# Will this change to a Trainium2 kernel pass its check?

The kernel runs 3 model parts in a row (gptneo, difft, gpt2xl) on the 8 cores of one Trainium2 chip. It is written with Tile and Bass and kept as a source tree under src/, which a build step joins into one file. The check builds it, runs it in the instruction-level simulator with the race detector on, and compares the outputs with a reference. The source before the change passes.

## The change

~~~diff
--- a/src/common/exchange.py
+++ b/src/common/exchange.py
@@ -1,7 +1,6 @@
 from contextlib import contextmanager
 from src.common.types import GROUPS
-RING = 8
-IN_FLIGHT = 2
+STEPS, SENDS = 8, 14
 class Exchange:
     def __init__(self, mesh, name, tiles):
         self.mesh, self.name, self.tiles, self.waited, self.arrived, self.got = mesh, name, tiles, False, {}, {}
@@ -14,7 +13,6 @@
         mesh.first = False
     def _send(self, piece, send, **pattern):
         mesh, tile = self.mesh, self.tiles[piece]
-        mesh.retire()
         arrived = mesh.ctx.tc.alloc_semaphore(f"got_{self.name}_{piece}", fresh=True)
         slot = mesh.slot()
         local = mesh.sent[slot]
@@ -25,7 +23,7 @@
         self.waited, self.arrived[piece] = True, (arrived, go.ins.remote_sem_inc())
         self.got[piece] = self.arrived[piece]
         mesh.counts[slot] += go.ins.local_sem_inc()
-        mesh.flying.append((mesh.phase, f"{self.name}_{piece}", slot, mesh.counts[slot], send))
+        mesh.flying.append((mesh.phase, f"{self.name}_{piece}", local, mesh.counts[slot], send))
     def scatter(self, piece, send):
         self._send(piece, send, rearrange="R p S f -> S p R f")
     def gather(self, piece, send):
@@ -36,18 +34,19 @@
             self.mesh.await_(engine, f"{self.name}_{piece}", sem, count, tile)
 class Mesh:
     def __init__(self, ctx):
-        self.ctx, self.first, self.count, self.phase, self.flying, self.owed = ctx, True, 0, 0, [], []
+        self.ctx, self.first, self.count, self.phase, self.flying = ctx, True, 0, 0, []
         self.signals, self.signalled = 0, ctx.tc.alloc_semaphore("signalled")
-        self.ring = [ctx.tc.alloc_semaphore(f"step_{i}") for i in range(RING)]
-        self.sent, self.counts, self.sends = [ctx.tc.alloc_semaphore(f"sent_{i}") for i in range(RING)], [0] * RING, 0
+        self.ring = [ctx.tc.alloc_semaphore(f"step_{i}") for i in range(STEPS)]
+        self.sent, self.counts, self.sends = [ctx.tc.alloc_semaphore(f"sent_{i}") for i in range(SENDS)], [0] * SENDS, 0
     def _step(self):
         self.count += 1
-        return self.ring[self.count % RING]
+        return self.ring[self.count % STEPS]
     def slot(self):
         self.sends += 1
-        while any(f[2] == self.sends % RING for f in self.flying):
-            self.retire(len(self.flying) - 1)
-        return self.sends % RING
+        slot = self.sends % SENDS
+        while any(f[2] is self.sent[slot] for f in self.flying):
+            self.retire(1)
+        return slot
     @contextmanager
     def section(self, name, tensors):
         step = self._step()
@@ -59,18 +58,17 @@
         with self.ctx.tc.tile_critical(name=f"wait_{name}", done={(step, 1): [tensor]}):
             engine.clobber_nop([engine.lower_ap(tensor)])
             engine.wait_ge(sem, count).then_inc(step, 1)
-    def retire(self, keep=IN_FLIGHT):
-        while self.flying and (len(self.flying) > keep or self.flying[0][0] < self.phase):
-            _, name, slot, count, send = self.flying.pop(0)
-            self.await_(self.ctx.nc.gpsimd, f"sent_{name}", self.sent[slot], count, send)
+    def retire(self, count):
+        for _, name, sem, total, send in self.flying[:count]:
+            self.await_(self.ctx.nc.gpsimd, f"sent_{name}", sem, total, send)
+        del self.flying[:count]
     def next_phase(self):
-        self.retire(len(self.flying))
+        self.retire(sum(f[0] < self.phase for f in self.flying))
         self.phase += 1
     def close(self):
-        self.retire(0)
+        self.retire(len(self.flying))
         with self.section("close", []):
-            for sem, count in (*self.owed, (self.signalled, self.signals)):
-                self.ctx.nc.gpsimd.wait_ge(sem, count)
+            self.ctx.nc.gpsimd.wait_ge(self.signalled, self.signals)
     def open(self, name, tiles):
         return Exchange(self, name.replace(".", "_"), tiles)
 
--- a/src/common/order.py
+++ b/src/common/order.py
@@ -21,4 +21,6 @@
         if next(stage, None) is None:
             return
         yield True
+def lazily(make):
+    yield from make()
 
--- a/src/common/rank0.py
+++ b/src/common/rank0.py
@@ -19,6 +19,6 @@
             rank, target, engines = route(arm)
             for recv, rows in blocks:
                 nc.gpsimd.remote_dma(recv[rank, :, :], rows, arrived, local, pid=target.pnc, routing_id=target.rid, dma_engine_mask=engines)
-    mesh.owed.append((local, ENGINES * len(blocks)))
+    mesh.flying += [(mesh.phase, f"{name}_{n}", local, ENGINES * len(blocks), rows) for n, (_, rows) in enumerate(blocks)]
     return arrived, CORES * ENGINES * len(blocks)
 
--- a/src/difft/config.py
+++ b/src/difft/config.py
@@ -9,7 +9,7 @@
     return OWN * len(CHUNKS[c])
 def first_slot(c):
     return OWN if c == "a" else 0
-_AT = {"a": dict(rd0="d.fa", h01="g.db", o1="d.fa", dn1="d.qb", mid1="d.fa", h0="g.ub", qkv="g.ub", att="g.db", o="g.db", mid="g.db", up="d.fa", dn="d.fa", fin="d.qb", out="x.a", out1="end"),
+_AT = {"a": dict(rd0="d.fa", h01="g.db", o1="d.fa", dn1="d.qb", mid1="d.fa", h0="g.ub", qkv="g.ub", att="g.db", o="g.db", mid="g.db", up="d.fa", dn="d.fa", fin="d.qb", out="d.qb", out1="d.ab"),
        "b": dict(rd0="d.ub", h01="d.qb", o1="x.a", dn1="x.f", mid1="d.ub", h0="d.fa", qkv="d.qb", att="d.qb", o="d.ab", mid="x.a", up="d.ub", dn="d.db", fin="x.f", out="end", out1="end")}
 def _per_chunk(name, size, first, last):
     return {f"d.{name}.{c}": (size(c), _AT[c].get(first, first), _AT[c].get(last, last)) for c in CHUNKS}
--- a/src/difft/qkv.py
+++ b/src/difft/qkv.py
@@ -30,15 +30,22 @@
         for j in range(len(CHUNKS[c])):
             out = rows[:, k0:k1, j * 128 : (j + 1) * 128].rearrange("p k (r i) -> p r k i", r=8)
             (nc.vector.tensor_copy if (j + p) % 2 else nc.scalar.copy)(out=out, in_=view[:, :, :, j * OWN : (j + 1) * OWN])
+    turned = []
+    def turn_last():
+        j, g, heads = turned.pop()
+        view = turn(ctx, [heads[:, h, :] for h in range(4)], 128, E)
+        evac(ctx, qT[:, :, j * 128 : (j + 1) * 128], view[:, 0:2, :], scale=SCALE)
+        evac(ctx, a["d.kT"][:, :, g * 128 : (g + 1) * 128], view[:, 2:4, :])
     for j, g in enumerate(CHUNKS[c]):
         def done(col, bank):
             if col:
                 evac(ctx, a["d.v"][:, g, :], bank)
-                return
-            turned = rotate(ctx, g, bank)
-            view = turn(ctx, [turned[:, h, :] for h in range(4)], 128, E)
-            evac(ctx, qT[:, :, j * 128 : (j + 1) * 128], view[:, 0:2, :], scale=SCALE)
-            evac(ctx, a["d.kT"][:, :, g * 128 : (g + 1) * 128], view[:, 2:4, :])
-        yield from tokens_still(ctx, lambda k: rows[:, k, j * 128 : (j + 1) * 128], 128, range(KD), [(0, 2 * VE, "mm"), (2 * VE, VE, "at")],
-                     lambda k, col: ctx.dw["qkv"](k)[:, col : col + (VE if col else 2 * VE)], done)
+            else:
+                turned.append((j, g, rotate(ctx, g, bank)))
+        for n, _ in enumerate(tokens_still(ctx, lambda k: rows[:, k, j * 128 : (j + 1) * 128], 128, range(KD), [(0, 2 * VE, "mm"), (2 * VE, VE, "at")],
+                                           lambda k, col: ctx.dw["qkv"](k)[:, col : col + (VE if col else 2 * VE)], done)):
+            if n == 0 and j:
+                turn_last()
+            yield True
+    turn_last()
 
--- a/src/gpt2xl/config.py
+++ b/src/gpt2xl/config.py
@@ -8,7 +8,7 @@
 SLOTS = KD * OWN
 BUFFERS = {
     "x.wqkv": (KD * 3 * QKV * 2, "d.qb", "x.a"),
-    "x.wo": (2 * D * 2, "d.qb", "x.a"),
+    "x.wo": (2 * D * 2, "d.ab", "x.a"),
     "x.wup": (KD * HID * 2, "d.ub", "x.f"),
     "x.wdn": (KF * D * 2, "d.ub", "x.f"),
     "x.cols": (91 * 4, "g.qa", "end"),
@@ -37,7 +37,7 @@
     "x.rd": (8 * SLOTS * 2, "d.db", "end"),
     "x.y": (SLOTS * 2, "end", "end"),
     "x.rows": (D * 2, "end", "end"),
-    "x.all": (8 * D * 2, "end", "end"),
+    "x.all": (8 * D * 2, "x.f", "end"),
 }
 EXCHANGES = {
     "x.h0": ("tokens", "x.hs", "x.h", KD, OWN, 1),
--- a/src/gpt2xl/ffn.py
+++ b/src/gpt2xl/ffn.py
@@ -18,16 +18,18 @@
 def down(ctx):
     w, hid, rows = ctx.xw["dn"], ctx.arena["x.hid"], dict(blocks(HID))
     yield from partial(ctx, "x.d", range(KF), lambda k, d, n: w(k)[:, d * 128 : d * 128 + n], lambda k: hid[0 : rows[k], k, :])
+def open_rows(ctx):
+    every = ctx.arena.new("x.all", [OWN, 8, D], BF16)
+    ctx.ex["x.all"] = ctx.mesh.open("x.all", [every])
 def finish(ctx):
     a, nc, n = ctx.arena, ctx.nc, OWN
-    y, rows, every = a.new("x.y", [128, KD, n], BF16), a.new("x.rows", [n, D], BF16), a.new("x.all", [n, 8, D], BF16)
-    exchange = ctx.mesh.open("x.all", [every])
+    y, rows, every = a.new("x.y", [128, KD, n], BF16), a.new("x.rows", [n, D], BF16), a["x.all"]
     yield from ctx.ex["x.d"].sums(y)
     nc.vector.tensor_add(out=y[:], in0=y[:], in1=a["x.x1"][:])
     for d0, d1 in ((0, 8), (8, 12)):
         evac(ctx, rows[:, d0 * 128 : d1 * 128].rearrange("p (b r) -> p b r", r=128), turn(ctx, [y[:, d, :] for d in range(d0, d1)], 128, n))
     evac(ctx, rows[:, 1536:D], turn(ctx, [y[0:64, 12, :]], 64, n)[:, 0, :])
-    exchange.gather(0, rows[:])
-    exchange.wait(nc.sync, 0)
+    ctx.ex["x.all"].gather(0, rows[:])
+    ctx.ex["x.all"].wait(nc.sync, 0)
     nc.sync.dma_start(out=ctx.outs[2].rearrange("(r j) d -> j r d", j=n), in_=every[:, 0:OWNERS, :])
 
--- a/src/gpt2xl/load.py
+++ b/src/gpt2xl/load.py
@@ -10,8 +10,6 @@
     ctx.xw = w
     w["qkv"] = Panels(ctx, "x.wqkv", D, 3 * QKV, 7, BF16)
     w["qkv"].load(ctx.stream, [(slice(j * QKV, (j + 1) * QKV), ins[f"gpt2xl_w_{n}"][:, ctx.mine(192, QKV)]) for j, n in enumerate(("q", "k", "v"))])
-    w["o"] = Panels(ctx, "x.wo", QKV, D, 2, BF16)
-    w["o"].load(ctx.stream, [(slice(0, D), ins["gpt2xl_w_o"][ctx.mine(192, QKV), :])])
 def weights2(ctx):
     w = ctx.xw
     w["up"] = Panels(ctx, "x.wup", D, HID, 7, BF16)
@@ -42,8 +40,12 @@
     for n, raw in enumerate(ctx.x_raw):
         for pair in range(2):
             bank = turn(ctx, [raw[:, j, 2 * pair : 2 * pair + 2, :].rearrange("p h e -> p (h e)") for j in range(STAGE)], 128, 128)
-            evac(ctx, kT[:, pair, n * STAGE : (n + 1) * STAGE, 0:PAST], bank, on="act")
+            evac(ctx, kT[:, pair, n * STAGE : (n + 1) * STAGE, 0:PAST], bank, on="dve" if pair else "act")
         yield True
+def weights_o(ctx):
+    w, ins = ctx.xw, ctx.ins
+    w["o"] = Panels(ctx, "x.wo", QKV, D, 2, BF16)
+    w["o"].load(ctx.stream, [(slice(0, D), ins["gpt2xl_w_o"][ctx.mine(192, QKV), :])])
 def values(ctx):
     ctx.xv = []
     for b in range(0, B, STAGE):
--- a/src/gptneo/config.py
+++ b/src/gptneo/config.py
@@ -7,8 +7,8 @@
     return 128 * len(CHUNKS[c])
 def slots(c):
     return OWN * len(CHUNKS[c])
-_AT = {"a": dict(mid1="g.ob", sum="g.fa", o1="g.ob", dn1="g.ub", qkv="g.qa", att="g.qb", o="g.qb", mid="g.qb", up="g.fa", dn="g.fa", fin="g.ub", out="x.a", out1="end"),
-       "b": dict(mid1="g.fa", sum="g.db", o1="g.fa", dn1="d.fa", qkv="g.qb", att="g.ob", o="g.ob", mid="g.fa", up="g.ub", dn="g.db", fin="d.fa", out="x.a", out1="end")}
+_AT = {"a": dict(mid1="g.ob", sum="g.fa", o1="g.ob", dn1="g.ub", qkv="g.qa", att="g.qb", o="g.qb", mid="g.qb", up="g.fa", dn="g.fa", fin="g.ub", out="g.ub", out1="g.db"),
+       "b": dict(mid1="g.fa", sum="g.db", o1="g.fa", dn1="d.fa", qkv="g.qb", att="g.ob", o="g.ob", mid="g.fa", up="g.ub", dn="g.db", fin="d.fa", out="d.qb", out1="d.ab")}
 def _per_chunk(name, size, first, last):
     return {f"g.{name}.{c}": (size(c), _AT[c].get(first, first), _AT[c].get(last, last)) for c in CHUNKS}
 BUFFERS = {
--- a/src/schedule.py
+++ b/src/schedule.py
@@ -1,5 +1,5 @@
 from src.common import consts, output
-from src.common.order import chain, part, run, weave
+from src.common.order import chain, lazily, part, run, weave
 from src.common.output import Output, token_tiles
 from src.common.shared import open_exchange
 from src.difft import attn as d_attn, config as d_config, ffn as d_ffn, finish as d_finish, load as d_load, oproj as d_oproj, qkv as d_qkv
@@ -10,9 +10,12 @@
     consts.make(c)
     g_load.columns(c)
     g_qkv.layer_norm(c)
-    run(g_load.weights1(c))
+    weights = g_load.weights1(c)
+    run(part(weights, 4))
     g_load.more_columns(c)
     d_load.small(c)
+    c.stream.gate(c.ex["g.h0.a"].exchange.got[1])
+    run(weights)
     x_load.small(c)
     c.stream.gate(c.ex["g.h0.b"].exchange.got[1])
     run(g_load.weights2(c), g_load.weights_up(c))
@@ -36,44 +39,50 @@
     d_load.weights1(c)
     weave(chain(g_ffn.up(c, "a"), g_ffn.down(c, "a")), (g_oproj.middle(c, "b"), 9, 2.5), (g_finish.sums(c, "a"), 27, 4))
 def g_ub(c):
-    weave(g_ffn.up(c, "b"), (g_finish.finish(c, "a"), 4, 1), (d_qkv.qkv(c, "a"), 11, 1.2))
+    y = Output(c, 0, "g.nat.a", g_config.slots("a"), g_config.D)
+    weave(g_ffn.up(c, "b"), (chain(g_finish.finish(c, "a"), y.turn(c.arena["g.y.a"], y.width)), 4, 1), (d_qkv.qkv(c, "a"), 11, 1.2))
     c.stream.gate(c.ex["d.h0.a"].exchange.got[1])
     d_load.weights2(c)
+    sent = output.send(c, "y0a", [y])
+    c.stores = [("y0a", [y], sent, [token_tiles(c, 0, g_config.CHUNKS["a"], g_config.OWN)])]
 def g_db(c):
     x_load.raw_keys(c)
     weave(g_ffn.down(c, "b"), (chain(d_attn.attention(c, "a"), d_oproj.project(c, "a")), 1, 0.9), (d_oproj.middle(c, "a"), 13, 1), (g_finish.sums(c, "b"), 12, 3))
+    output.store(c, *c.stores.pop())
 def d_fa(c):
     weave(chain(d_ffn.up(c, "a"), d_ffn.down(c, "a")), (g_finish.finish(c, "b"), 1, 2))
 def d_qb(c):
     c.stream.gate(c.ex["d.h0.b"].exchange.got[1])
     x_load.weights1(c)
     main = chain(d_qkv.qkv(c, "b"), x_load.keys(c), x_qkv.qkv(c))
-    weave(main, (chain(d_finish.finish(c, "a"), x_qkv.first_norm(c)), 6, 1), (d_attn.attention(c, "b"), 5, 2))
+    y0, y1 = Output(c, 0, "g.nat.b", g_config.slots("b"), g_config.D), Output(c, 1, "d.nat.a", d_config.slots("a"), d_config.D)
+    first = chain(d_finish.finish(c, "a"), x_qkv.first_norm(c), y0.turn(c.arena["g.y.b"], y0.width), lazily(lambda: y1.turn(c.arena["d.y.a"], y1.width)))
+    weave(main, (first, 6, 1), (d_attn.attention(c, "b"), 5, 2))
+    sent = output.send(c, "y0b", [y0, y1])
+    c.stores.append(("y0b", [y0, y1], sent, [token_tiles(c, 0, g_config.CHUNKS["b"], g_config.OWN), token_tiles(c, 1, d_config.CHUNKS["a"], d_config.OWN)]))
 def d_ab(c):
+    x_load.weights_o(c)
     x_load.values(c)
     run(d_oproj.project(c, "b"))
 def x_a(c):
-    c.out = [Output(c, 0, f"g.nat.{k}", g_config.slots(k), g_config.D) for k in "ab"] + [Output(c, 1, "d.nat.a", d_config.slots("a"), d_config.D)]
-    turns = [o.turn(c.arena[y], o.width) for o, y in zip(c.out, ("g.y.a", "g.y.b", "d.y.a"))]
-    weave(chain(x_attn.attention(c), x_oproj.project(c)), (d_oproj.middle(c, "b"), 4, 2), (chain(*turns), 1, 1))
+    output.store(c, *c.stores.pop())
+    weave(chain(x_attn.attention(c), x_oproj.project(c)), (d_oproj.middle(c, "b"), 4, 2))
 def d_ub(c):
-    c.out_sent = output.send(c, "first", c.out)
     c.stream.gate(c.ex["d.h1.b"].exchange.got[1])
     x_load.weights2(c)
     x_load.weights3(c)
     weave(d_ffn.up(c, "b"), (x_oproj.middle(c), 3, 2))
 def d_db(c):
-    tiles = [token_tiles(c, 0, g_config.CHUNKS[k], g_config.OWN) for k in "ab"] + [token_tiles(c, 1, d_config.CHUNKS["a"], d_config.OWN)]
-    output.store(c, "first", c.out, c.out_sent, tiles)
     run(d_ffn.down(c, "b"))
 def x_f(c):
+    x_ffn.open_rows(c)
     weave(chain(x_ffn.up(c), x_ffn.down(c)), (d_finish.finish(c, "b"), 8, 4))
 def end(c):
     y1 = Output(c, 1, "d.nat.b", d_config.slots("b"), d_config.D)
     run(y1.turn(c.arena["d.y.b"], y1.width))
-    sent = output.send(c, "last", [y1])
+    sent = output.send(c, "y1b", [y1])
     run(x_ffn.finish(c))
-    output.store(c, "last", [y1], sent, [token_tiles(c, 1, d_config.CHUNKS["b"], d_config.OWN)])
+    output.store(c, "y1b", [y1], sent, [token_tiles(c, 1, d_config.CHUNKS["b"], d_config.OWN)])
 PHASES = [
     ("load", ("g.h0.a", "g.h0.b"), lambda c: start(c)),
     ("g.qa", (), lambda c: g_qa(c)),
~~~

## Review

The diff moves phases in src/difft/config.py: for chunk a, out goes from x.a to d.qb and out1 from end to d.ab. In src/difft/qkv.py it delays the turn of each token block until the next block has begun, and the last block's turn until after the loop. Which d buffers take these names, and what sizes and phases do they carry?

~~~text
$ cat -n src/difft/config.py | sed -n '1,64p'
1	T, D, HID, E, VE = 512, 1536, 512, 96, 192
2	KD, KF = D // 128, HID // 128
3	EPS, SCALE, OUT_SCALE, LAM0 = 1e-5, 0.102062073, 0.4, 0.6
4	CHUNKS = {"a": (0,), "b": (1, 2, 3)}
5	OWN = 16
6	def tokens(c):
7	    return 128 * len(CHUNKS[c])
8	def slots(c):
9	    return OWN * len(CHUNKS[c])
10	def first_slot(c):
11	    return OWN if c == "a" else 0
12	_AT = {"a": dict(rd0="d.fa", h01="g.db", o1="d.fa", dn1="d.qb", mid1="d.fa", h0="g.ub", qkv="g.ub", att="g.db", o="g.db", mid="g.db", up="d.fa", dn="d.fa", fin="d.qb", out="x.a", out1="end"),
13	       "b": dict(rd0="d.ub", h01="d.qb", o1="x.a", dn1="x.f", mid1="d.ub", h0="d.fa", qkv="d.qb", att="d.qb", o="d.ab", mid="x.a", up="d.ub", dn="d.db", fin="x.f", out="end", out1="end")}
14	def _per_chunk(name, size, first, last):
15	    return {f"d.{name}.{c}": (size(c), _AT[c].get(first, first), _AT[c].get(last, last)) for c in CHUNKS}
16	BUFFERS = {
17	    "d.wqkv": (KD * 576 * 2, "g.fa", "d.qb"),
18	    "d.wo": (2 * D * 2, "g.fa", "d.ab"),
19	    "d.wgu": (KD * 2 * HID * 2, "g.ub", "d.ub"),
20	    "d.wdn": (KF * D * 2, "g.ub", "d.db"),
21	    "d.cols": (24 * 4, "g.qa", "x.a"),
22	    "d.cols.rows": (256, "load", "g.qa"),
23	    "d.raw": (768 + 384, "load", "g.qa"),
24	    "d.trig": (4 * 2 * 48 * 2, "load", "d.qb"),
25	    "d.gh": (VE * 4, "g.qa", "d.ab"),
26	    "d.cut": (4, "g.qa", "d.ab"),
27	    "d.kT": (2 * T * 2, "g.ub", "d.ab"),
28	    "d.v": (4 * VE * 2, "g.ub", "d.ab"),
29	    **_per_chunk("h0s", lambda c: KD * slots(c) * 2, "h0", "h01"),
30	    **_per_chunk("h0", lambda c: KD * tokens(c) * 2, "h0", "qkv"),
31	    **_per_chunk("h0n", lambda c: KD * tokens(c) * 2, "qkv", "qkv"),
32	    **_per_chunk("qT", lambda c: 2 * tokens(c) * 2, "qkv", "att"),
33	    **_per_chunk("mixT", lambda c: 2 * tokens(c) * 2, "att", "o"),
34	    **_per_chunk("so", lambda c: KD * tokens(c) * 2, "o", "o1"),
35	    **_per_chunk("ro", lambda c: KD * tokens(c) * 2, "o", "mid"),
36	    **_per_chunk("yo", lambda c: KD * slots(c) * 2, "mid", "mid"),
37	    **_per_chunk("x1", lambda c: KD * slots(c) * 4, "mid", "fin"),
38	    **_per_chunk("hs", lambda c: KD * slots(c) * 2, "mid", "mid1"),
39	    **_per_chunk("hag", lambda c: KD * tokens(c) * 2, "mid", "up"),
40	    **_per_chunk("hid", lambda c: KF * tokens(c) * 2, "up", "dn"),
41	    **_per_chunk("sd", lambda c: KD * tokens(c) * 2, "rd0", "dn1"),
42	    **_per_chunk("rd", lambda c: KD * tokens(c) * 2, "rd0", "fin"),
43	    **_per_chunk("y", lambda c: KD * slots(c) * 2, "fin", "end"),
44	    **_per_chunk("nat", lambda c: D * 2, "out", "out1"),
45	}
46	EXCHANGES = {}
47	for _c in CHUNKS:
48	    EXCHANGES[f"d.h0.{_c}"] = ("tokens", f"d.h0s.{_c}", f"d.h0.{_c}", KD, slots(_c), 2)
49	    EXCHANGES[f"d.o.{_c}"] = ("sums", f"d.so.{_c}", f"d.ro.{_c}", KD, slots(_c), 2)
50	    EXCHANGES[f"d.h1.{_c}"] = ("tokens", f"d.hs.{_c}", f"d.hag.{_c}", KD, slots(_c), 2)
51	    EXCHANGES[f"d.d.{_c}"] = ("sums", f"d.sd.{_c}", f"d.rd.{_c}", KD, slots(_c), 2)
52	_ALL = ("core_a", "core_b", "hbm")
53	SHARDS = {
54	    **{f"difft_w_{n}": (None, _ALL) for n in ("q", "k", "v", "mgate", "mup")},
55	    "difft_w_o": (_ALL, None),
56	    "difft_w_mdown": (_ALL, None),
57	}
~~~

d.qT.b spans d.qb to d.qb, d.kT and d.v span g.ub to d.ab, and d.y.a begins in d.qb; d.nat.a would span d.qb to d.ab. Phase d_qb weaves d_attn.attention of chunk b with the qkv whose turns the diff delays. What do the numbers given to weave in src/common/order.py mean, and when does each side advance?

~~~text
$ cat -n src/common/order.py | sed -n '1,24p'
1	def run(*stages):
2	    for stage in stages:
3	        for _ in stage:
4	            pass
5	def weave(main, *sides):
6	    due = [float(start) for _, start, _ in sides]
7	    open_ = [True] * len(sides)
8	    for unit, _ in enumerate(main, 1):
9	        for n, (stage, _, every) in enumerate(sides):
10	            while open_[n] and unit >= due[n]:
11	                open_[n] = next(stage, None) is not None
12	                due[n] += every
13	    for n, (stage, _, _) in enumerate(sides):
14	        if open_[n]:
15	            run(stage)
16	def chain(*stages):
17	    for stage in stages:
18	        yield from stage
19	def part(stage, units):
20	    for _ in range(units):
21	        if next(stage, None) is None:
22	            return
23	        yield True
~~~

In weave (order.py lines 5 to 15) the first number is the main unit at which a side is first drawn, the second the spacing of its later draws. The diff's d_qb hunk weaves d_attn.attention of chunk b against the delayed turns in src/difft/qkv.py. Which slices of qT, kT and v does the attention read first?

~~~text
$ cat -n src/difft/attn.py | sed -n '1,64p'
1	from src.common.evac import evac
2	from src.common.norm import rsqrt_of
3	from src.common.softmax import add_mask, exp_rows, pipeline
4	from src.common.transpose import turn
5	from src.common.types import ACTF, ALU, BF16
6	from src.difft.config import CHUNKS, E, EPS, OUT_SCALE, VE, tokens
7	def attention(ctx, c):
8	    nc, a = ctx.nc, ctx.arena
9	    kT, v, qT = a["d.kT"], a["d.v"], a[f"d.qT.{c}"]
10	    mixT = a.new(f"d.mixT.{c}", [E, 2, tokens(c)], BF16)
11	    probs, turned, mixed = {}, {}, {}
12	    def scores(u):
13	        n, g = u
14	        keys, maps = g + 1, []
15	        for m in range(2):
16	            s = ctx.mm("at")
17	            nc.tensor.matmul(s[:, 0 : keys * 128], lhsT=qT[:, m, n * 128 : (n + 1) * 128], rhs=kT[:, m, 0 : keys * 128], start=True, stop=False)
18	            add_mask(ctx, s[:, g * 128 : keys * 128], a["c.causal"], True)
19	            maps.append(exp_rows(ctx, s[:, 0 : keys * 128]))
20	        (e0, inv0), (e1, inv1) = maps
21	        nc.vector.tensor_scalar(out=e1, in0=e1, scalar1=inv1, scalar2=a["d.cut"][:], op0=ALU.mult, op1=ALU.mult)
22	        nc.vector.scalar_tensor_tensor(out=e0, in0=e0, scalar=inv0, in1=e1, op0=ALU.mult, op1=ALU.subtract)
23	        probs[u] = e0
24	    def turn_probs(u):
25	        keys = u[1] + 1
26	        turned[u] = ctx.work.tile([128, 4, 128], BF16, name="pT", tag="pT")
27	        evac(ctx, turned[u][:, 0:keys, :], turn(ctx, [probs[u][:, j * 128 : (j + 1) * 128] for j in range(keys)], 128, 128))
28	    def mix(u):
29	        keys, m = u[1] + 1, ctx.mm()[:, 0:VE]
30	        for j in range(keys):
31	            nc.tensor.matmul(m, lhsT=turned[u][:, j, :], rhs=v[:, j, :], start=j == 0, stop=j == keys - 1)
32	        sq, total = ctx.work.tile([128, VE], BF16, name="mix_sq", tag="mix_sq", bufs=1), ctx.tiny("mix_ss")
33	        nc.scalar.activation(out=sq[:], in_=m, func=ACTF.Square, accum_out=total[:])
34	        r = rsqrt_of(ctx, total[:], VE, EPS)
35	        nc.vector.tensor_scalar_mul(out=r, in0=r, scalar1=OUT_SCALE)
36	        mixed[u] = ctx.work.tile([128, 2, E], BF16, name="mixn", tag="mixn")
37	        nc.vector.scalar_tensor_tensor(out=mixed[u][:].rearrange("p h e -> p (h e)"), in0=m, scalar=r, in1=a["d.gh"][:], op0=ALU.mult, op1=ALU.mult)
38	    def turn_mix(u):
39	        evac(ctx, mixT[:, :, u[0] * 128 : (u[0] + 1) * 128], turn(ctx, [mixed[u][:, h, :] for h in range(2)], 128, E))
40	    yield from pipeline(list(enumerate(CHUNKS[c])), (scores, 0), (turn_probs, 2), (mix, 3), (turn_mix, 5))
~~~

weave draws from a side once the main unit reaches its start, then once per step; attn.py line 17 reads qT block n and kT blocks 0 to g, line 31 reads v. For chunk b in d_qb, start is 5 and step 2. Which units does qkv yield before its token blocks, and what does the old code do at line 30 onward?

~~~text
$ cat -n src/difft/qkv.py | sed -n '1,46p'
1	from src.common.evac import evac
2	from src.common.matmul import tokens_still
3	from src.common.transpose import turn
4	from src.common.types import ALU, BF16, F32
5	from src.difft.config import CHUNKS, E, KD, OWN, SCALE, T, VE, tokens
6	def rotate(ctx, g, bank):
7	    nc, trig = ctx.nc, ctx.arena["d.trig"]
8	    view = bank.rearrange("p (h two a) -> p h two a", h=4, two=2)
9	    cos = trig[:, 0, g, :].unsqueeze(1).unsqueeze(1).broadcast_to([128, 4, 2, 48])
10	    sin = trig[:, 1, g, :].unsqueeze(1).broadcast_to([128, 4, 48])
11	    by_cos = ctx.sums.tile([128, 4, 2, 48], F32, name="by_cos", tag="centred")
12	    by_sin = ctx.sums.tile([128, 4, 2, 48], F32, name="by_sin", tag="scaled")
13	    out = ctx.work.tile([128, 4, 2, 48], BF16, name="turned", tag="turned")
14	    nc.vector.tensor_tensor(out=by_cos[:], in0=view, in1=cos, op=ALU.mult)
15	    nc.vector.tensor_tensor(out=by_sin[:, :, 0, :], in0=view[:, :, 1, :], in1=sin, op=ALU.mult)
16	    nc.vector.tensor_tensor(out=by_sin[:, :, 1, :], in0=view[:, :, 0, :], in1=sin, op=ALU.mult)
17	    nc.vector.tensor_tensor(out=out[:, :, 0, :], in0=by_cos[:, :, 0, :], in1=by_sin[:, :, 0, :], op=ALU.subtract)
18	    nc.vector.tensor_tensor(out=out[:, :, 1, :], in0=by_cos[:, :, 1, :], in1=by_sin[:, :, 1, :], op=ALU.add)
19	    return out[:].rearrange("p h two a -> p h (two a)")
20	def qkv(ctx, c):
21	    a, nc = ctx.arena, ctx.nc
22	    if c == "a":
23	        a.new("d.kT", [E, 2, T], BF16)
24	        a.new("d.v", [128, 4, VE], BF16)
25	    qT = a.new(f"d.qT.{c}", [E, 2, tokens(c)], BF16)
26	    rows = a.new(f"d.h0n.{c}", [128, KD, tokens(c)], BF16)
27	    h0 = ctx.ex[f"d.h0.{c}"]
28	    for p in range(h0.pieces):
29	        (k0, k1), view = h0.span(p), h0.received(p)
30	        for j in range(len(CHUNKS[c])):
31	            out = rows[:, k0:k1, j * 128 : (j + 1) * 128].rearrange("p k (r i) -> p r k i", r=8)
32	            (nc.vector.tensor_copy if (j + p) % 2 else nc.scalar.copy)(out=out, in_=view[:, :, :, j * OWN : (j + 1) * OWN])
33	    for j, g in enumerate(CHUNKS[c]):
34	        def done(col, bank):
35	            if col:
36	                evac(ctx, a["d.v"][:, g, :], bank)
37	                return
38	            turned = rotate(ctx, g, bank)
39	            view = turn(ctx, [turned[:, h, :] for h in range(4)], 128, E)
40	            evac(ctx, qT[:, :, j * 128 : (j + 1) * 128], view[:, 0:2, :], scale=SCALE)
41	            evac(ctx, a["d.kT"][:, :, g * 128 : (g + 1) * 128], view[:, 2:4, :])
42	        yield from tokens_still(ctx, lambda k: rows[:, k, j * 128 : (j + 1) * 128], 128, range(KD), [(0, 2 * VE, "mm"), (2 * VE, VE, "at")],
43	                     lambda k, col: ctx.dw["qkv"](k)[:, col : col + (VE if col else 2 * VE)], done)
~~~

qkv yields no unit before its token blocks: its yields all come from line 42. attn.py line 18 and qkv in the diff depend on helpers; the diff's tokens_still hunk counts its yields with n. How many units does tokens_still yield for one token block, and at which of them does it call done for each column range?

~~~text
$ cat -n src/common/matmul.py | sed -n '1,50p'
1	UNIT = 8
2	def weights_still(ctx, outs, ks, weight, moving, n, done, kind="mm", lead=0, pieces=1, unit=UNIT):
3	    count, ks = 0, list(ks)
4	    cut = len(ks) // pieces
5	    groups = [outs[:lead]] * bool(lead) + [[o] for o in outs[lead:]]
6	    for group in groups:
7	        banks = [ctx.mm(kind) for _ in group]
8	        for piece in range(pieces if len(group) > 1 else 1):
9	            part = ks[piece * cut : (piece + 1) * cut] if len(group) > 1 else ks
10	            for (m, rows), bank in zip(group, banks):
11	                for k in part:
12	                    ctx.nc.tensor.matmul(bank[0:rows, 0:n], lhsT=weight(k, m), rhs=moving(k), start=k == ks[0], stop=k == ks[-1])
13	                    count += 1
14	                    if k != ks[-1] and count % unit == 0:
15	                        yield True
16	                if part[-1] == ks[-1]:
17	                    done(m, bank[0:rows, 0:n])
18	                    if count % unit == 0:
19	                        yield True
20	def tokens_still(ctx, tokens, rows, ks, cols, weight, done):
21	    banks = {c: ctx.mm(kind) for c, _, kind in cols}
22	    for i, k in enumerate(ks):
23	        for c, width, _ in cols:
24	            ctx.nc.tensor.matmul(banks[c][0:rows, 0:width], lhsT=tokens(k), rhs=weight(k, c), start=i == 0, stop=i == len(ks) - 1)
25	        if i % 4 == 3 and i < len(ks) - 1:
26	            yield True
27	    for c, width, _ in cols:
28	        done(c, banks[c][0:rows, 0:width])
29	    yield True
~~~

With KD 12, matmul.py lines 22 to 29 yield at i 3, i 7 and the end: three units a block, nine for chunk b. The new last turn runs after unit 9, while draws fall at units 5, 7 and 9. Where does pipeline, imported in attn.py line 3, yield?

~~~text
$ grep -rnE 'def pipeline|def exp_rows|def add_mask|yield|for step|for tick' src/common/softmax.py
3:def exp_rows(ctx, scores, name="exps", width=512):
13:def add_mask(ctx, scores, mask, stop):
15:def pipeline(units, *phases):
21:        yield True
~~~

The grep shows a single yield in pipeline, softmax.py lines 15 to 21, but not what runs before it, so that remains open. Does one draw run scores for exactly one new unit, so that the third draw, at main unit 9, reaches scores of index 2 with g 3?

~~~text
$ cat -n src/common/softmax.py | sed -n '1,24p'
1	from src.common.rsqrt import use_ln_exp
2	from src.common.types import ACTF, ALU, AXIS, BF16
3	def exp_rows(ctx, scores, name="exps", width=512):
4	    nc, (rows, n) = ctx.nc, scores.shape
5	    top, total = ctx.tiny("row_max"), ctx.tiny("row_sum")
6	    nc.vector.tensor_reduce(out=top[0:rows, :], in_=scores, axis=AXIS.X, op=ALU.max, negate=True)
7	    use_ln_exp(ctx)
8	    e = ctx.work.tile([128, width], BF16, name=name, tag=name, bufs=4)
9	    nc.scalar.activation(out=e[0:rows, 0:n], in_=scores, func=ACTF.Exp, bias=top[0:rows, :], scale=1.0, accum_out=total[0:rows, :])
10	    inv = ctx.tiny("row_inv")
11	    nc.vector.reciprocal(out=inv[0:rows, :], in_=total[0:rows, :])
12	    return e[0:rows, 0:n], inv[0:rows, :]
13	def add_mask(ctx, scores, mask, stop):
14	    ctx.nc.tensor.matmul(scores, lhsT=ctx.arena["c.ident"][:], rhs=mask[:], start=False, stop=stop)
15	def pipeline(units, *phases):
16	    last = max(lag for _, lag in phases)
17	    for t in range(len(units) + last):
18	        for phase, lag in reversed(phases):
19	            if 0 <= t - lag < len(units):
20	                phase(units[t - lag])
21	        yield True
~~~

In softmax.py lines 17 to 21 one draw runs each phase on at most one unit. attn.py line 9 takes qT and kT through the arena, and qkv.py line 25 makes qT with a.new. Where in src/common is the arena that places these tiles?

~~~text
$ grep -rnE 'class Arena|def new|def place|def __getitem__|tile_critical|\.release\(|arena\.|memset' src/common
src/common/output.py:8:        self.rows = ctx.arena.new(name, [n, width], BF16)
src/common/arena.py:29:class Arena:
src/common/arena.py:33:    def new(self, name, shape, dtype):
src/common/arena.py:49:    def __getitem__(self, name):
src/common/stream.py:12:        with tc.tile_critical(name=f"load_{self.next}", done={(sem, 16 * len(pieces)): [tile[:]]}):
src/common/stream.py:25:            self.tiles.append(ctx.arena.piece(name, at, [part, n, cols], dtype))
src/common/shared.py:6:    return [ctx.arena.piece(name, p * size, [128, *shape], BF16) for p in range(pieces)]
src/common/consts.py:5:    nc.gpsimd.memset(ident[:], 1.0)
src/common/consts.py:8:    nc.gpsimd.memset(causal[:], 0.0)
src/common/consts.py:11:    nc.gpsimd.memset(far[:], 0.0)
src/common/consts.py:14:    nc.vector.memset(ones[:], 1.0)
src/common/consts.py:15:    nc.vector.memset(pool.new("c.eps", [128, 1], F32)[:], ctx.eps)
src/common/consts.py:17:    nc.vector.memset(ones16[:], 1.0)
src/common/vectors.py:7:        stage = self.stage = ctx.arena.new(f"{name}.rows", [128, 128], BF16)
src/common/vectors.py:9:            nc.gpsimd.memset(stage[:], 0.0)
src/common/vectors.py:24:        self.tile = ctx.arena.new(self.name, [128, rows], F32)
src/common/exchange.py:54:        with self.ctx.tc.tile_critical(name=name, done={(step, 1): tensors}):
src/common/exchange.py:59:        with self.ctx.tc.tile_critical(name=f"wait_{name}", done={(step, 1): [tensor]}):
~~~

pipeline lines 17 to 21 run scores on one unit per draw, so the draw at unit 9 runs scores of (2, 3), ahead of the last turn_last; the grep puts class Arena at arena.py line 29. Does the arena clear or track the bytes of d.qT.b and d.kT, or do they hold what stood there before?

~~~text
$ cat -n src/common/arena.py | sed -n '1,66p'
1	import random
2	from src.common.types import size_of
3	LINE = 64
4	def _place(names, spans):
5	    placed, offsets = [], {}
6	    for name in names:
7	        size, lo, hi = spans[name]
8	        spot = 0
9	        for start, end in sorted((o, o + n) for o, n, a, b in placed if a <= hi and lo <= b):
10	            if spot + size <= start:
11	                break
12	            spot = max(spot, end)
13	        placed.append((spot, size, lo, hi))
14	        offsets[name] = spot
15	    return offsets, max(o + n for o, n, _, _ in placed)
16	def pack(buffers, order, tries=60):
17	    at, spans = {s: n for n, s in enumerate(order)}, {}
18	    for name, (size, first, last) in buffers.items():
19	        spans[name] = (-(-size // LINE) * LINE, at[first], at[last])
20	        assert at[first] <= at[last], name
21	    need = max(sum(n for n, lo, hi in spans.values() if lo <= s <= hi) for s in range(len(order)))
22	    draw, names = random.Random(1), sorted(spans, key=lambda b: (-spans[b][0], b))
23	    best = _place(names, spans)
24	    for _ in range(tries):
25	        if best[1] > need:
26	            noise = {b: spans[b][0] * (spans[b][2] - spans[b][1] + 1) ** draw.uniform(0, 1) * draw.uniform(0.5, 1.5) for b in names}
27	            best = min(best, _place(sorted(names, key=lambda b: -noise[b]), spans), key=lambda r: r[1])
28	    return best
29	class Arena:
30	    def __init__(self, pool, buffers, order):
31	        self.pool, self.buffers, self.tiles = pool, buffers, {}
32	        self.offsets, self.used = pack(buffers, order)
33	    def new(self, name, shape, dtype):
34	        free = size_of(dtype)
35	        for n in shape[1:]:
36	            free *= n
37	        assert free <= self.buffers[name][0], (name, free, self.buffers[name])
38	        assert name not in self.tiles, name
39	        self.tiles[name] = self.pool.tile(list(shape), dtype, name=name.replace(".", "_"), offset=self.offsets[name])
40	        return self.tiles[name]
41	    def piece(self, name, at, shape, dtype):
42	        free = size_of(dtype)
43	        for n in shape[1:]:
44	            free *= n
45	        assert at + free <= self.buffers[name][0], (name, at, free)
46	        key = f"{name}.{at}"
47	        self.tiles[key] = self.pool.tile(list(shape), dtype, name=key.replace(".", "_"), offset=self.offsets[name] + at)
48	        return self.tiles[key]
49	    def __getitem__(self, name):
50	        return self.tiles[name]
~~~

Arena.new and Arena.piece make tiles at offsets and clear no bytes. The read of kT at attn.py line 17 would come in program order ahead of the write in turn_last. Does a library that Tile or the simulator uses reject such a read while building?

~~~text
$ grep -rnE '[Uu]ninit|[Uu]nwritten|before (it is|being|any) writ|never written|not written|read.before.writ|poison' lib/concourse
(library or docs, not printed)
~~~

arena.py lines 33 to 40 only make pool tiles at offsets and write nothing, so qT block 2 keeps older bytes. For the build question, the grep pointed to timeline_sim.py lines 176 and 287, a check switch. Does the build stage hold any line that raises on an uninitialized read?

~~~text
$ grep -rnE '[Uu]ninitiali[sz]ed.{0,40}(read|SBUF|PSUM|memory|raise)|check_uninitialized_reads|reads? (of )?(uninit|unwritten)|no (prior )?writer' lib/concourse
(library or docs, not printed)
~~~

Where an uninitialized read raises remains open. The diff also removes owed and IN_FLIGHT and changes the arguments of retire in exchange.py, which could leave a caller broken or a count unmet. Which lines of src call retire, use owed, flying, slot or next_phase, and would any call site outside the diff fail?

~~~text
$ grep -rnE 'retire\(|owed|flying|\.slot\(|next_phase|IN_FLIGHT|RING|out_sent|c\.out\b|ctx\.out\b|c\.stores' src
src/schedule.py:56:    c.out = [Output(c, 0, f"g.nat.{k}", g_config.slots(k), g_config.D) for k in "ab"] + [Output(c, 1, "d.nat.a", d_config.slots("a"), d_config.D)]
src/schedule.py:57:    turns = [o.turn(c.arena[y], o.width) for o, y in zip(c.out, ("g.y.a", "g.y.b", "d.y.a"))]
src/schedule.py:60:    c.out_sent = output.send(c, "first", c.out)
src/schedule.py:67:    output.store(c, "first", c.out, c.out_sent, tiles)
src/schedule.py:101:            ctx.mesh.next_phase()
src/common/rank0.py:22:    mesh.owed.append((local, ENGINES * len(blocks)))
src/common/stream.py:2:RING = 16
src/common/stream.py:5:        self.ctx, self.sems, self.next = ctx, [ctx.tc.alloc_semaphore(f"stream_{i}") for i in range(RING)], 0
src/common/stream.py:10:        tc, sem = self.ctx.tc, self.sems[self.next % RING]
src/common/exchange.py:3:RING = 8
src/common/exchange.py:4:IN_FLIGHT = 2
src/common/exchange.py:17:        mesh.retire()
src/common/exchange.py:19:        slot = mesh.slot()
src/common/exchange.py:28:        mesh.flying.append((mesh.phase, f"{self.name}_{piece}", slot, mesh.counts[slot], send))
src/common/exchange.py:39:        self.ctx, self.first, self.count, self.phase, self.flying, self.owed = ctx, True, 0, 0, [], []
src/common/exchange.py:41:        self.ring = [ctx.tc.alloc_semaphore(f"step_{i}") for i in range(RING)]
src/common/exchange.py:42:        self.sent, self.counts, self.sends = [ctx.tc.alloc_semaphore(f"sent_{i}") for i in range(RING)], [0] * RING, 0
src/common/exchange.py:45:        return self.ring[self.count % RING]
src/common/exchange.py:48:        while any(f[2] == self.sends % RING for f in self.flying):
src/common/exchange.py:49:            self.retire(len(self.flying) - 1)
src/common/exchange.py:50:        return self.sends % RING
src/common/exchange.py:62:    def retire(self, keep=IN_FLIGHT):
src/common/exchange.py:63:        while self.flying and (len(self.flying) > keep or self.flying[0][0] < self.phase):
src/common/exchange.py:64:            _, name, slot, count, send = self.flying.pop(0)
src/common/exchange.py:66:    def next_phase(self):
src/common/exchange.py:67:        self.retire(len(self.flying))
src/common/exchange.py:70:        self.retire(0)
src/common/exchange.py:72:            for sem, count in (*self.owed, (self.signalled, self.signals)):
~~~

The grep in src answers the call-site question: next_phase is called at schedule.py line 101, and each retire and owed use outside that sits in the hunks. The other grep shows the uninitialized-read switch in simulator files, at bass_interp_rust.pyi lines 453 and 1131; no build raise was shown. Does the changed kernel fail by a bad read, as attn.py line 17 against the last turn_last suggests?

## Verdict

1. In src/difft/qkv.py the old done (lines 34 to 41) wrote qT block j and kT block g before the block's last yield. The change writes them in turn_last, at the first unit of the next block, or, for the last block, after its last yield.
2. matmul.py lines 22 to 29 yield at i 3, i 7 and the end (KD 12), so chunk b's three blocks are main units 1 to 9. The turns now fall before the yield of unit 4, before the yield of unit 7, and after unit 9.
3. d_qb weaves d_attn.attention of b with start 5 and step 2; order.py lines 8 to 12 draw at units 5, 7 and 9. pipeline (softmax.py lines 17 to 21) runs scores of index 0, 1 and 2 there.
4. Draws 5 and 7 are safe. Draw 9 runs scores of (2, 3): attn.py line 17 reads qT columns 256 to 383 and kT columns 0 to 511. The old order wrote them before unit 9; now the weave resumes main only after that draw, so the write follows the read in program order. Tile likely orders the later write after the read, which does not help.
5. arena.py lines 33 to 40 write nothing, so the bytes are unwritten or another tensor's.
6. Still open: the new lifetimes in the memory plan, the 14 send slots with rank0's flying entries, and the moved x.wo load. No line read makes them fire; step 4 weighs most: bad read.

Forecast: bad read.

## The check

~~~text
tile_stack_gptneo_difft_gpt2xl.py: 39 modules, 1419 lines
E   concourse.bass_interp.WorkerFailure: Worker process crashed during simulation: 1 (exit code 1), 2 (exit code 1), 3 (exit code 1), 4 (exit code 1), 5 (exit code 1), 6 (exit code 1), 7 (exit code 1), 8 (exit code 1)
E   Worker 1 raised RuntimeError: Attempt to read data for sbuf tensor d_qT_b_3843 (id: 250) accessed memory that's potentially conflicting with
E     - d_h0n_a_1857 (debug: Some(OpDebugInfo(OpDebugInfoData { op_name: None, tensorizer_id: None, filename: Some("tile_stack_gptneo_difft_gpt2xl.py"), lineno: Some(51), bass_funcname: Some("common_arena__Arena.new"), kernel_name: Some("test_tile_stack_gptneo_difft_gpt2xl:timed_kernel"), 
E    [len(self.mem_ids) = 381]
E   caused by RuntimeError: in instruction I-11317: OpDebugInfo(OpDebugInfoData { op_name: None, tensorizer_id: None, filename: Some("tile_stack_gptneo_difft_gpt2xl.py"), lineno: Some(564), bass_funcname: Some("difft_attn__attention.<locals>.scores"), kernel_name: Some("test_tile_stack_gptneo_difft_gpt2xl:timed_kernel"), 
E   (The other workers' errors are in this exception's `raised`, and on stderr.)
1 failed
~~~

## Finding the cause

The run named a read of d_qT_b in scores of attn.py over bytes last written through d_h0n_a, which confirms a read of unwritten qT columns. A cure could move the draws of attention in d_qb or the last turn. What do the changed d_qb and its neighbours look like, and what follows unit 9 in the main chain?

~~~text
$ cat -n src/schedule.py | sed -n '36,90p'
36	    weave(g_attn.attention(c, "b"), (g_oproj.middle(c, "a"), 1, 1.3))
37	    run(g_oproj.project(c, "b"))
38	def g_fa(c):
39	    d_load.weights1(c)
40	    weave(chain(g_ffn.up(c, "a"), g_ffn.down(c, "a")), (g_oproj.middle(c, "b"), 9, 2.5), (g_finish.sums(c, "a"), 27, 4))
41	def g_ub(c):
42	    y = Output(c, 0, "g.nat.a", g_config.slots("a"), g_config.D)
43	    weave(g_ffn.up(c, "b"), (chain(g_finish.finish(c, "a"), y.turn(c.arena["g.y.a"], y.width)), 4, 1), (d_qkv.qkv(c, "a"), 11, 1.2))
44	    c.stream.gate(c.ex["d.h0.a"].exchange.got[1])
45	    d_load.weights2(c)
46	    sent = output.send(c, "y0a", [y])
47	    c.stores = [("y0a", [y], sent, [token_tiles(c, 0, g_config.CHUNKS["a"], g_config.OWN)])]
48	def g_db(c):
49	    x_load.raw_keys(c)
50	    weave(g_ffn.down(c, "b"), (chain(d_attn.attention(c, "a"), d_oproj.project(c, "a")), 1, 0.9), (d_oproj.middle(c, "a"), 13, 1), (g_finish.sums(c, "b"), 12, 3))
51	    output.store(c, *c.stores.pop())
52	def d_fa(c):
53	    weave(chain(d_ffn.up(c, "a"), d_ffn.down(c, "a")), (g_finish.finish(c, "b"), 1, 2))
54	def d_qb(c):
55	    c.stream.gate(c.ex["d.h0.b"].exchange.got[1])
56	    x_load.weights1(c)
57	    main = chain(d_qkv.qkv(c, "b"), x_load.keys(c), x_qkv.qkv(c))
58	    y0, y1 = Output(c, 0, "g.nat.b", g_config.slots("b"), g_config.D), Output(c, 1, "d.nat.a", d_config.slots("a"), d_config.D)
59	    first = chain(d_finish.finish(c, "a"), x_qkv.first_norm(c), y0.turn(c.arena["g.y.b"], y0.width), lazily(lambda: y1.turn(c.arena["d.y.a"], y1.width)))
60	    weave(main, (first, 6, 1), (d_attn.attention(c, "b"), 5, 2))
61	    sent = output.send(c, "y0b", [y0, y1])
62	    c.stores.append(("y0b", [y0, y1], sent, [token_tiles(c, 0, g_config.CHUNKS["b"], g_config.OWN), token_tiles(c, 1, d_config.CHUNKS["a"], d_config.OWN)]))
63	def d_ab(c):
64	    x_load.weights_o(c)
65	    x_load.values(c)
66	    run(d_oproj.project(c, "b"))
67	def x_a(c):
68	    output.store(c, *c.stores.pop())
69	    weave(chain(x_attn.attention(c), x_oproj.project(c)), (d_oproj.middle(c, "b"), 4, 2))
70	def d_ub(c):
71	    c.stream.gate(c.ex["d.h1.b"].exchange.got[1])
72	    x_load.weights2(c)
73	    x_load.weights3(c)
74	    weave(d_ffn.up(c, "b"), (x_oproj.middle(c), 3, 2))
75	def d_db(c):
76	    run(d_ffn.down(c, "b"))
77	def x_f(c):
78	    x_ffn.open_rows(c)
79	    weave(chain(x_ffn.up(c), x_ffn.down(c)), (d_finish.finish(c, "b"), 8, 4))
80	def end(c):
81	    y1 = Output(c, 1, "d.nat.b", d_config.slots("b"), d_config.D)
82	    run(y1.turn(c.arena["d.y.b"], y1.width))
83	    sent = output.send(c, "y1b", [y1])
84	    run(x_ffn.finish(c))
85	    output.store(c, "y1b", [y1], sent, [token_tiles(c, 1, d_config.CHUNKS["b"], d_config.OWN)])
86	PHASES = [
87	    ("load", ("g.h0.a", "g.h0.b"), lambda c: start(c)),
88	    ("g.qa", (), lambda c: g_qa(c)),
89	    ("g.qb", ("g.o.a", "g.h1.a"), lambda c: g_qb(c)),
90	    ("g.ob", ("g.o.b",), lambda c: g_ob(c)),
~~~

In schedule.py lines 54 to 62, d_qb still draws attention with start 5 and step 2, and x_load.keys follows qkv in the main chain. The tokens_still call in qkv takes banks of kind mm and at, and attn.py line 16 takes two of kind at while a block may hold one. How many banks does each kind have in src, and which lines take the kind at?

~~~text
$ grep -rnE 'def mm|def tiny|"at"|tile_pool|bufs=|MemorySpace|space=' src
src/gptneo/attn.py:15:        s = ctx.mm("at")
src/common/norm.py:22:    mean = ctx.small.tile([128, n], F32, name="mean", tag="mean", bufs=2)
src/common/norm.py:54:    total = ctx.small.tile([128, n], F32, name="block_sum", tag="block_sum", bufs=2)
src/common/ctx.py:14:        self.small = stack.enter_context(tc.sbuf_pool(name="small", bufs=4))
src/common/ctx.py:15:        self.work = stack.enter_context(tc.sbuf_pool(name="work", bufs=2))
src/common/ctx.py:16:        self.sums = stack.enter_context(tc.sbuf_pool(name="sums", bufs=1))
src/common/ctx.py:17:        self.arena = Arena(stack.enter_context(tc.sbuf_pool(name="arena", bufs=1)), buffers, order)
src/common/ctx.py:20:            "mm": stack.enter_context(tc.psum_pool(name="ps_mm", bufs=3)),
src/common/ctx.py:21:            "tp": stack.enter_context(tc.psum_pool(name="ps_tp", bufs=2)),
src/common/ctx.py:22:            "at": stack.enter_context(tc.psum_pool(name="ps_at", bufs=2)),
src/common/ctx.py:23:            "st": stack.enter_context(tc.psum_pool(name="ps_st", bufs=1)),
src/common/ctx.py:25:    def mm(self, kind="mm"):
src/common/ctx.py:29:    def tiny(self, name, cols=1):
src/common/softmax.py:8:    e = ctx.work.tile([128, width], BF16, name=name, tag=name, bufs=4)
src/common/rsqrt.py:10:    y = ctx.small.tile([128, n], F32, name=name, tag=name, bufs=2)[0:p, :]
src/difft/attn.py:16:            s = ctx.mm("at")
src/difft/attn.py:32:        sq, total = ctx.work.tile([128, VE], BF16, name="mix_sq", tag="mix_sq", bufs=1), ctx.tiny("mix_ss")
src/difft/qkv.py:45:        for n, _ in enumerate(tokens_still(ctx, lambda k: rows[:, k, j * 128 : (j + 1) * 128], 128, range(KD), [(0, 2 * VE, "mm"), (2 * VE, VE, "at")],
src/gpt2xl/attn.py:12:        scores = ctx.mm("at")[0 : 2 * B, 0:KEYS]
~~~

ctx.py lines 20 to 23 give the pools bufs 3 for mm, 2 for tp, 2 for at and 1 for st. The crash named d_qT_b as the tensor read and d_h0n_a as the conflicting one, and check.log holds the whole output. Which tensors and instructions do its RuntimeError lines name for the workers, and does any line name another fault than the read of d_qT_b?

~~~text
$ grep -rnE 'raised RuntimeError|Attempt to read data|Race|in instruction' check.log
17:RuntimeError: in instruction I-11317: OpDebugInfo(OpDebugInfoData { op_name: None, tensorizer_id: None, filename: Some("tile_stack_gptneo_difft_gpt2xl.py"), lineno: Some(564), bass_funcname: Some("difft_attn__attention.<locals>.scores"), kernel_name: Some("test_tile_stack_gptneo_di
33:RuntimeError: Attempt to read data for sbuf tensor d_qT_b_3843 (id: 250) accessed memory that's potentially conflicting with
37:RuntimeError: in instruction I-11317: OpDebugInfo(OpDebugInfoData { op_name: None, tensorizer_id: None, filename: Some("tile_stack_gptneo_difft_gpt2xl.py"), lineno: Some(564), bass_funcname: Some("difft_attn__attention.<locals>.scores"), kernel_name: Some("test_tile_stack_gptneo_di
53:RuntimeError: Attempt to read data for sbuf tensor d_qT_b_3843 (id: 250) accessed memory that's potentially conflicting with
57:RuntimeError: in instruction I-11317: OpDebugInfo(OpDebugInfoData { op_name: None, tensorizer_id: None, filename: Some("tile_stack_gptneo_difft_gpt2xl.py"), lineno: Some(564), bass_funcname: Some("difft_attn__attention.<locals>.scores"), kernel_name: Some("test_tile_stack_gptneo_di
73:RuntimeError: Attempt to read data for sbuf tensor d_qT_b_3843 (id: 250) accessed memory that's potentially conflicting with
77:RuntimeError: in instruction I-11317: OpDebugInfo(OpDebugInfoData { op_name: None, tensorizer_id: None, filename: Some("tile_stack_gptneo_difft_gpt2xl.py"), lineno: Some(564), bass_funcname: Some("difft_attn__attention.<locals>.scores"), kernel_name: Some("test_tile_stack_gptneo_di
93:RuntimeError: Attempt to read data for sbuf tensor d_qT_b_3843 (id: 250) accessed memory that's potentially conflicting with
97:RuntimeError: in instruction I-11317: OpDebugInfo(OpDebugInfoData { op_name: None, tensorizer_id: None, filename: Some("tile_stack_gptneo_difft_gpt2xl.py"), lineno: Some(564), bass_funcname: Some("difft_attn__attention.<locals>.scores"), kernel_name: Some("test_tile_stack_gptneo_di
113:RuntimeError: Attempt to read data for sbuf tensor d_qT_b_3843 (id: 250) accessed memory that's potentially conflicting with
117:RuntimeError: in instruction I-11317: OpDebugInfo(OpDebugInfoData { op_name: None, tensorizer_id: None, filename: Some("tile_stack_gptneo_difft_gpt2xl.py"), lineno: Some(564), bass_funcname: Some("difft_attn__attention.<locals>.scores"), kernel_name: Some("test_tile_stack_gptneo_d
133:RuntimeError: Attempt to read data for sbuf tensor d_qT_b_3843 (id: 250) accessed memory that's potentially conflicting with
[cut]
~~~

The lines show two at banks in ctx.py line 22, the unchanged draw numbers on schedule.py line 60, and in check.log one fault, the d_qT_b read in scores. At units 6, 8 and 10 each scores draw would follow its turn, since unit 10 lies past the last turn_last. Does a later start cure the run?

The message names a read of d_qT_b in scores of src/difft/attn.py whose bytes were last written through d_h0n_a. In src/difft/qkv.py the change moved each turn into turn_last: block 0 is turned before unit 4 is yielded, block 1 before unit 7, and block 2 after unit 9. schedule.py line 60 still draws attention at units 5, 7 and 9. pipeline runs scores of index 2 on the third draw, so at unit 9 it reads qT columns 256 to 383 and kT block 3 before the main chain resumes and writes them. Before the change those writes came ahead of the yield of unit 9. The deferred turn in qkv, left with the old start of 5 in d_qb, set it off.

~~~diff
--- a/src/schedule.py
+++ b/src/schedule.py
@@ -57,7 +57,7 @@
     main = chain(d_qkv.qkv(c, "b"), x_load.keys(c), x_qkv.qkv(c))
     y0, y1 = Output(c, 0, "g.nat.b", g_config.slots("b"), g_config.D), Output(c, 1, "d.nat.a", d_config.slots("a"), d_config.D)
     first = chain(d_finish.finish(c, "a"), x_qkv.first_norm(c), y0.turn(c.arena["g.y.b"], y0.width), lazily(lambda: y1.turn(c.arena["d.y.a"], y1.width)))
-    weave(main, (first, 6, 1), (d_attn.attention(c, "b"), 5, 2))
+    weave(main, (first, 6, 1), (d_attn.attention(c, "b"), 6, 2))
     sent = output.send(c, "y0b", [y0, y1])
     c.stores.append(("y0b", [y0, y1], sent, [token_tiles(c, 0, g_config.CHUNKS["b"], g_config.OWN), token_tiles(c, 1, d_config.CHUNKS["a"], d_config.OWN)]))
 def d_ab(c):
~~~

The check likely passes. Attention draws at units 6, 8 and 10 find blocks 0, 1 and 2 turned, because the last turn_last runs before unit 10 is yielded. The deferred turns stay. The memory plan and the send slots, which the failed run had not finished exercising, remain unproved.

~~~text
tile_stack_gptneo_difft_gpt2xl.py: 39 modules, 1419 lines
Relative error of output 0 in the simulator: 4.757e-03
Relative error of output 1 in the simulator: 6.747e-03
Relative error of output 2 in the simulator: 8.115e-03
1 passed
~~~

## Why

In src/difft/qkv.py the change defers each block's turn to turn_last, so for chunk b the last block's qT and kT columns are written after main unit 9 has been yielded. In src/schedule.py, d_qb still placed the first three attention draws at units 5, 7 and 9. The third draw runs scores for (2, 3), which reads those columns before the main chain resumes. The check reported a read of d_qT_b in scores over bytes potentially conflicting with d_h0n_a. Moving only the start from 5 to 6, hence these draws to 6, 8 and 10, passed. The message names d_qT_b; the runs do not isolate the kT read. In these runs, the check failed where chunk b's third scores draw came before its last block's turn in program order, and passed where it came after.

Read before the verdict: src/difft/config.py:1-64, src/common/order.py:1-24, src/difft/attn.py:1-64, src/difft/qkv.py:1-46, src/common/matmul.py:1-50, src/common/softmax.py:1-24, src/common/arena.py:1-66.
